# Will this change to a Trainium2 kernel pass its check?

The kernel runs 3 model parts in a row (internlm, longf, tinymoe) on the 8 cores of one Trainium2 chip. It is written with Tile and Bass and kept as a source tree under src/, which a build step joins into one file. The check builds it, runs it in the instruction-level simulator with the race detector on, and compares the outputs with a reference. The source before the change passes.

## The change

~~~diff
--- a/src/common/consts.py
+++ b/src/common/consts.py
@@ -19,6 +19,8 @@
         self.owned = area.take("owned", [P, PAD + ROWS + PAD], BF16, "load-out")
         nc.gpsimd.memset(self.ident[:], 1.0)
         keep(nc, self.ident[:], -1, ALU.is_equal, 0, 1, 0.0)
+        nc.gpsimd.memset(self.owned[:], 0.0)
+        self.spread_owners(self.owned[:, PAD : PAD + ROWS])
         nc.gpsimd.memset(self.upto[:], 0.0)
         keep(nc, self.upto[:], -1, ALU.is_ge, 0, 1, MASKED)
         nc.gpsimd.memset(self.half[:], -0.5)
@@ -26,8 +28,6 @@
         keep(nc, self.eighth[:], -1, ALU.is_equal, 0, 1, 0.0)
     def late(self):
         self.nc.gpsimd.memset(self.one[:], 1.0)
-        self.nc.gpsimd.memset(self.owned[:], 0.0)
-        self.spread_owners(self.owned[:, PAD : PAD + ROWS])
         self.nc.gpsimd.memset(self.since[:], 0.0)
         keep(self.nc, self.since[:], 1, ALU.is_ge, 0, -1, MASKED)
     def spread_owners(self, out):
--- a/src/internlm/attention.py
+++ b/src/internlm/attention.py
@@ -24,11 +24,11 @@
 def weigh(k, plan, i):
     begin_weights(k, plan, i)
     end_weights(k, plan, i)
-def flip_weights(k, plan, i):
+def flip_weights(k, plan, i, engines=("dve", "act")):
     count = i + 1
     turned = plan.weightsT.take()
-    turns = k.pairs if count == TILES else k.turns
-    for g, engine in enumerate(("dve", "act")):
+    turns = k.flips if count == TILES else k.turns
+    for g, engine in enumerate(engines):
         bank = turns.take("turn", [P, count, P], BF16)
         flip(k.nc, bank, [plan.weighted[i][g][:, j, :] for j in range(count)], k.consts.ident)
         copy(k.nc, engine, turned[:, :count, g, :], bank[:])
--- a/src/internlm/output.py
+++ b/src/internlm/output.py
@@ -12,14 +12,15 @@
     return plan.y_far[:, i * FAR_COLUMNS : (i + 1) * FAR_COLUMNS]
 def own_first(plan):
     return plan.y_far[:, TILES * FAR_COLUMNS :]
-def project_near(k, link, plan, i):
+def project_near(k, plan, i):
     out = project_columns(k, k.outputs, plan, i, plan.w_near, plan.x_near[:, i, :])
     if i == 0:
         copy(k.nc, "act", own_first(plan), out[:])
         return
-    y = plan.y.take()
-    copy(k.nc, "dve", y[:], out[:])
-    link.gather(plan.y_near[i][:], y[:], "R t c -> S t R c")
+    plan.own[i] = plan.y.take()
+    copy(k.nc, "act" if i == TILES - 1 else "dve", plan.own[i][:], out[:])
+def send_near(link, plan, i):
+    link.gather(plan.y_near[i][:], plan.own[i][:], "R t c -> S t R c")
 def project_far(k, plan, i):
     out = project_columns(k, k.far, plan, i, plan.w_far, plan.x_far[:, i, :])
     copy(k.nc, "act", own_far(plan, i), out[:])
--- a/src/internlm/plan.py
+++ b/src/internlm/plan.py
@@ -46,7 +46,7 @@
         self.weightsT = s.ring("weightsT", [P, TILES, QUERIES, P], BF16, 1, "attn1")
         self.small = s.ring("small", [P, 4, QUERIES], F32, 4, "attn1")
         self.mix = s.ring("mix", [P, QUERIES, P], BF16, 3, "attn1")
-        self.scaled, self.flipped, self.projected, self.heads, self.scored, self.weighted = {}, {}, {}, {}, {}, {}
+        self.scaled, self.flipped, self.projected, self.heads, self.scored, self.weighted, self.own = {}, {}, {}, {}, {}, {}, {}
     def angles_of(self, i):
         part = next(n for n, tiles in enumerate(ANGLE_PARTS) if i in tiles)
         return [t[:, i - ANGLE_PARTS[part][0], :] for t in self.angles[part]]
--- a/src/longf/plan.py
+++ b/src/longf/plan.py
@@ -22,12 +22,13 @@
         self.weightsT = s.ring("weights2T", [P, 3, P], BF16, 4, "attn2-crit2")
         self.small = s.ring("small2", [P, 4, HEADS], F32, 4, "attn2-crit2")
         self.v = s.take("v2", [P, TILES, HEADS * HEAD], BF16, "attn2-crit2")
+        self.qk = s.ring("qk2", [P, 2 * HEADS * HEAD], BF16, 2, "attn2-crit2")
         self.qkT = s.take("qk2T", [P, 2, TOKENS], BF16, "attn2-crit2")
         s = k.area(WORK, WORK_END - 1760)
         self.mix = s.take("mix2", [P, TOKENS], BF16, "attn2-ffn2")
         self.mix_all = s.take("mix2_all", [P, CORES, OWN], BF16, "attn2-ffn2")
         self.near_wide = s.ring("near_wide", [NEAR, WIDTH], BF16, 1, "crit2")
-        self.scored, self.weighted, self.flipped = {}, {}, {}
+        self.scored, self.weighted, self.flipped, self.projected = {}, {}, {}, {}
     def _near(self, k):
         s = k.area(LATE, LATE + 24_576)
         self.xT = s.ring("x2T", [P, STEPS, P], BF16, 2, "attn2-crit2")
--- a/src/longf/qkv.py
+++ b/src/longf/qkv.py
@@ -1,13 +1,26 @@
 from src.common.evac import copy
-from src.common.pe import chain
-from src.common.types import F32, P
-from src.longf.config import HEAD, HEADS, ROW_QKV, ROWS, SCALE, STEPS
+from src.common.pe import chain, flip
+from src.common.types import ALU, BF16, F32, P
+from src.longf.config import HEAD, HEADS, QKV, ROW_QKV, ROWS, SCALE, STEPS
 WIDE = HEADS * HEAD
 QUERY, KEY, VALUE = range(3)
 def columns(which):
     return slice(which * WIDE, (which + 1) * WIDE)
-def project(k, plan, j, *parts):
-    out, ones = k.sums.take("qkv2", [P, len(parts), P], F32), k.consts.row(ROW_QKV, ROWS, P)
+def project(k, plan, j):
+    out = k.sums.take("qkv2", [P, QKV], F32)
+    bias = (k.consts.row(ROW_QKV, ROWS, P), plan.rows[:, 0:QKV])
+    chain(k.nc, out[:], [bias, *((plan.flipped[j][:, s, :], plan.w_qkv[:, s, :]) for s in range(STEPS))])
+    plan.projected[j] = plan.qk.take()
+    copy(k.nc, "act", plan.projected[j][:], out[:, : 2 * WIDE])
+    copy(k.nc, "act", plan.v[:, j, :], out[:, columns(VALUE)])
+def flip_heads(k, plan, j):
+    bank = k.flips.take("flip", [P, 2, P], BF16)
+    flip(k.nc, bank, [plan.projected[j][:, columns(n)] for n in (QUERY, KEY)], k.consts.ident)
+    tokens = slice(j * P, (j + 1) * P)
+    k.nc.vector.tensor_single_scalar(plan.qkT[:, QUERY, tokens], bank[:, QUERY, :], SCALE, ALU.mult)
+    copy(k.nc, "dve", plan.qkT[:, KEY, tokens], bank[:, KEY, :])
+def project_flipped(k, plan, j, *parts):
+    out, ones, tokens = k.sums.take("qkv2", [P, len(parts), P], F32), k.consts.row(ROW_QKV, ROWS, P), slice(j * P, (j + 1) * P)
     for n, which in enumerate(parts):
         bias, w = plan.rows[:, columns(which)], plan.w_qkv[:, :, columns(which)]
         steps = [(plan.flipped[j][:, s, :], w[:, s, :]) for s in range(STEPS)]
@@ -17,7 +30,7 @@
         if which == VALUE:
             copy(k.nc, "act", plan.v[:, j, :], out[:, n, :])
         elif which == KEY:
-            copy(k.nc, "dve", plan.qkT[:, KEY, j * P : (j + 1) * P], out[:, n, :])
+            copy(k.nc, "dve", plan.qkT[:, KEY, tokens], out[:, n, :])
         else:
-            k.nc.scalar.mul(plan.qkT[:, QUERY, j * P : (j + 1) * P], out[:, n, :], SCALE)
+            k.nc.scalar.mul(plan.qkT[:, QUERY, tokens], out[:, n, :], SCALE)
 
--- a/src/schedule.py
+++ b/src/schedule.py
@@ -61,9 +61,10 @@
             "weigh": lambda i: attention1.weigh(k, p, i),
             "begin_weights": lambda i: attention1.begin_weights(k, p, i),
             "end_weights": lambda i: attention1.end_weights(k, p, i),
-            "flip_weights": lambda i: attention1.flip_weights(k, p, i),
+            "flip_weights": lambda i, *engines: attention1.flip_weights(k, p, i, engines or ("dve", "act")),
             "mix": lambda i: attention1.mix_values(k, self.link, p, i),
-            "near_out": lambda i: output1.project_near(k, self.link, p, i),
+            "near_out": lambda i: output1.project_near(k, p, i),
+            "send_near": lambda i: output1.send_near(self.link, p, i),
             "far_out": lambda i: output1.project_far(k, p, i),
             "send_far": lambda: output1.send_far(self.link, p),
             "store_near": lambda *tiles: output1.store_near(k, p, tiles),
@@ -116,7 +117,10 @@
             "flip_rows": lambda: params2.flip_rows(k, p),
             "spread_norm": lambda n: own.spread_norm(k, p, n),
             "flip2": lambda j: tokens2.flip_tokens(k, p, self.one, j),
-            "project2": lambda j, *parts: qkv2.project(k, p, j, *parts or (qkv2.KEY, qkv2.QUERY, qkv2.VALUE)),
+            "project2": lambda j: qkv2.project(k, p, j),
+            "flip_heads2": lambda j: qkv2.flip_heads(k, p, j),
+            "keys2": lambda j: qkv2.project_flipped(k, p, j, qkv2.KEY, qkv2.VALUE),
+            "queries2": lambda j: qkv2.project_flipped(k, p, j, qkv2.QUERY),
             "links": lambda n: (near_links, last_links)[n](),
             "load_heads": lambda: self.load(loads2.head_loads(k, p, self.pool_core)),
             "load_biases": lambda: self.load(loads2.bias_loads(k, p, self.core)),
--- a/src/score.py
+++ b/src/score.py
@@ -19,6 +19,10 @@
 begin_weights = step("begin_weights")
 end_weights = step("end_weights")
 near_out = step("near_out")
+send_near = step("send_near")
+flip_heads2 = step("flip_heads2")
+keys2 = step("keys2")
+queries2 = step("queries2")
 far_out = step("far_out")
 send_far = step("send_far")
 store_near = step("store_near")
@@ -69,17 +73,19 @@
     project(2, 3), turn(2), stats(4), late_consts(),
     project(3, 0), flip_heads(2), flip_weights(1), project(3, 1), mix(1), weigh(2), flip(4), project(3, 2), project(3, 3),
     turn(3), flip_weights(2), project(4, 0), flip_heads(3), mix(2), weigh(3), project(4, 1), project(4, 2), project(4, 3),
-    flip_weights(3), turn(4), mix(3), near_out(1), flip_heads(4), begin_weights(4), near_out(2), end_weights(4), wake(20), near_out(3),
+    flip_weights(3), turn(4), mix(3), near_out(1), send_near(1), flip_heads(4), begin_weights(4), near_out(2), send_near(2), end_weights(4),
+    warm(1), near_out(3), send_near(3),
 )
 CROSSING = (
-    links(0), near_consts(), flip2(0), project2(0), mark(1), load_lift(0, 0, after=1), flip2(1), project2(1), flip2(2), project2(2, 1, 2),
+    links(0), near_consts(), flip2(0), project2(0), flip2(1), flip_heads2(0), project2(1), mark(1), load_lift(0, 0, after=1), flip2(2),
+    flip_heads2(1), keys2(2),
 )
 LONGF = (
-    near_attend(0), flip_weights(4), near_attend(1), near(0), mix(4), near_attend(2), near_attend(3),
-    project2(2, 0), flip_rows(), weigh2(0), mark(2), load_lift(0, 1, after=2), load_lift(1, after=2), near_out(4), wake(8),
-    near(1), far_out(3), near(2), far_out(2), near(3), near(4), wake(8), near(5), near(6),
-    flip2(3), project2(3), load_small(), wake(8),
-    near(7), near(8), mark_sent(3), load_lower(0, after=3), load_lift(2), merge_gains(), weigh2(1), far_out(4), far_out(0), near_out(0),
+    near_attend(0), near_attend(1), near(0), flip_weights(4, "act", "act"), warm(1), near_attend(2), near_attend(3), mix(4),
+    queries2(2), flip_rows(), weigh2(0), mark(2), load_lift(0, 1, after=2), load_lift(1, after=2), warm(1),
+    near(1), near_out(4), far_out(3), near(2), send_near(4), near(3), near(4), wake(8), near(5), near(6),
+    flip2(3), project2(3), load_small(), flip_heads2(3), warm(1),
+    near(7), far_out(2), near(8), mark_sent(3), load_lower(0, after=3), load_lift(2), merge_gains(), weigh2(1), far_out(4), far_out(0), near_out(0),
     load_own(),
 )
 TINYMOE = (
~~~

## Review

The change moves the owned constants earlier, splits near_out from send_near, reroutes flips to k.flips and adds a ring qk2. How does src/schedule.py dispatch these steps, and what links does it create?

~~~text
$ cat -n src/schedule.py | sed -n '1,80p'
1	from contextlib import ExitStack
2	from src import score
3	from src.common.exchange import exchange
4	from src.common.pe import keep_warm
5	from src.common.program import Program
6	from src.common.types import ENGINE, F32, P
7	from src.internlm import attention as attention1
8	from src.internlm import loads as loads1
9	from src.internlm import output as output1
10	from src.internlm import qkv as qkv1
11	from src.internlm import tokens as tokens1
12	from src.internlm.config import STEPS as STEPS1
13	from src.internlm.config import TILES as TILES1
14	from src.internlm.plan import Plan as Plan1
15	from src.longf import attention as attention2
16	from src.longf import loads as loads2
17	from src.longf import near, own
18	from src.longf import params as params2
19	from src.longf import qkv as qkv2
20	from src.longf import tokens as tokens2
21	from src.longf.plan import Plan as Plan2
22	from src.tinymoe import experts as experts3
23	from src.tinymoe import loads as loads3
24	from src.tinymoe import output as output3
25	from src.tinymoe import tokens as tokens3
26	from src.tinymoe.pipeline import Pipeline
27	from src.tinymoe.plan import Plan as Plan3
28	QUARTER = STEPS1 // 4
29	LATER_SENDS = 13
30	class Schedule:
31	    def __init__(self, k):
32	        self.k = k
33	        self.one, self.two, self.three = Plan1(k), Plan2(k), Plan3(k)
34	        self.links = ExitStack()
35	        self.link = self.mark = None
36	        self.steps = self.internlm() | self.longf() | self.tinymoe()
37	    def connect(self, outs, sends, stream=None, spare=0):
38	        self.links.close()
39	        self.link = self.links.enter_context(exchange(self.k.tc, outs, sends, stream, spare))
40	    def play(self, steps):
41	        for step in steps:
42	            self.mark = step.after
43	            self.steps[step.name](*step.numbers)
44	    def load(self, loads):
45	        self.k.stream.load(loads, self.mark)
46	    def begin(self):
47	        self.load(loads1.first_loads(self.k, self.one))
48	        self.core, self.pool_core = self.k.nc.sync.partition_id(), self.k.nc.gpsimd.partition_id()
49	        self.connect([t[:] for t in self.one.mix_all[:-1] + [self.one.y_near[i] for i in (1, 2, 3)]], 2 * TILES1 - 3, spare=LATER_SENDS)
50	    def internlm(self):
51	        k, p = self.k, self.one
52	        return {
53	            "load_w_o": lambda: self.load(loads1.output_loads(k, p, self.pool_core)),
54	            "stats": lambda i: tokens1.statistics(k, p, i, self.pool_core),
55	            "flip": lambda i: tokens1.flip_tokens(k, p, i),
56	            "spread_gain": lambda: tokens1.spread_gain(k, p),
57	            "scale": lambda i: tokens1.scale_tokens(k, p, i),
58	            "project": lambda i, q: qkv1.project(k, p, i, range(q * QUARTER, (q + 1) * QUARTER)),
59	            "turn": lambda i: qkv1.turn_heads(k, p, i),
60	            "flip_heads": lambda i: qkv1.flip_heads(k, p, i),
61	            "weigh": lambda i: attention1.weigh(k, p, i),
62	            "begin_weights": lambda i: attention1.begin_weights(k, p, i),
63	            "end_weights": lambda i: attention1.end_weights(k, p, i),
64	            "flip_weights": lambda i: attention1.flip_weights(k, p, i),
65	            "mix": lambda i: attention1.mix_values(k, self.link, p, i),
66	            "near_out": lambda i: output1.project_near(k, self.link, p, i),
67	            "far_out": lambda i: output1.project_far(k, p, i),
68	            "send_far": lambda: output1.send_far(self.link, p),
69	            "store_near": lambda *tiles: output1.store_near(k, p, tiles),
70	            "store_far": lambda: output1.store_far(k, self.link, p),
71	        }
72	    def longf(self):
73	        k, p = self.k, self.two
74	        def near_links():
75	            arrivals = (p.near_mix_all, p.near_parts, p.near_out_rows, self.one.mix_all[-1], self.one.y_near[4])
76	            self.connect([t[:] for t in arrivals], 5, "near")
77	        def last_links():
78	            arrivals = (p.mix_all, p.midT_all, *p.parts, self.three.parts, self.three.y_all)
79	            self.connect([*(t[:] for t in arrivals), self.one.far[:, :, :]], 8, "last")
80	        group = attention2.near_group()
~~~

In the second half of src/schedule.py, how do wake, warm, mark, links and own act, and which tiles do they hold?

~~~text
$ cat -n src/schedule.py | sed -n '81,160p'
81	        tile = attention2.tile_group
82	        near_steps = (
83	            lambda: near.begin_projection(k, p, self.one),
84	            lambda: near.end_projection(k, p),
85	            lambda: near.norm_mid(k, p),
86	            lambda: near.flip_mid(k, p),
87	            lambda: near.lift(k, p),
88	            lambda: near.begin_lower(k, p),
89	            lambda: near.lower(k, self.link, p),
90	            lambda: near.sum_parts(k, p),
91	            lambda: near.norm_sums(k, self.link, p),
92	        )
93	        near_attention = (
94	            lambda: attention2.score_heads(k, p, group),
95	            lambda: attention2.soften(k, p, group),
96	            lambda: attention2.flip_weights(k, p, group),
97	            lambda: (attention2.mix_values(k, p, group, p.near_mix[:]), attention2.gather_near(self.link, p)),
98	        )
99	        own_steps = (
100	            lambda: attention2.scatter_own(self.link, p),
101	            lambda: own.project(k, p),
102	            lambda: own.gather_mid(k, self.link, p),
103	            lambda: own.scatter_parts(self.link, p, 0),
104	            lambda: own.scatter_parts(self.link, p, 1),
105	            lambda: own.finish(k, p),
106	            lambda: own.send(self.link, p),
107	        )
108	        return {
109	            "mark": lambda n: k.marks.pass_by(k.nc.tensor, n),
110	            "mark_sent": lambda n: k.marks.pass_by(k.nc.gpsimd, n),
111	            "hold_sends": lambda n: k.marks.hold_sends(n),
112	            "late_consts": lambda: k.consts.late(),
113	            "wake": lambda n: keep_warm(k.nc, k.flips.take("warm", [P, P], F32)[:], k.consts.ident[:], n),
114	            "warm": lambda n, bank=0: keep_warm(k.nc, k.arena.psum("warm", [P, 512], F32, bank)[:], p.w_o[:, 0, 0:512], 2 * n),
115	            "near_consts": lambda: near.constants(k, p),
116	            "flip_rows": lambda: params2.flip_rows(k, p),
117	            "spread_norm": lambda n: own.spread_norm(k, p, n),
118	            "flip2": lambda j: tokens2.flip_tokens(k, p, self.one, j),
119	            "project2": lambda j, *parts: qkv2.project(k, p, j, *parts or (qkv2.KEY, qkv2.QUERY, qkv2.VALUE)),
120	            "links": lambda n: (near_links, last_links)[n](),
121	            "load_heads": lambda: self.load(loads2.head_loads(k, p, self.pool_core)),
122	            "load_biases": lambda: self.load(loads2.bias_loads(k, p, self.core)),
123	            "load_rows": lambda: self.load(loads2.row_loads(k, p)),
124	            "load_own": lambda: loads2.load_own_rows(k, p, self.one),
125	            "weigh2": lambda j: attention2.weigh(k, p, tile(j)),
126	            "flip_weights2": lambda j: attention2.flip_weights(k, p, tile(j)),
127	            "mix2": lambda j: attention2.mix_values(k, p, tile(j), attention2.owned(p, j)),
128	            "near_attend": lambda n: near_attention[n](),
129	            "near": lambda n: near_steps[n](),
130	            "own": lambda n: own_steps[n](),
131	            "own_lift": lambda f: own.lift(k, p, f),
132	            "own_lower": lambda j: [own.lower(k, p, j, h) for h in range(2)],
133	        }
134	    def tinymoe(self):
135	        k, p = self.k, self.three
136	        sums, hidden = {}, {}
137	        def lift(x, *quarters):
138	            for quarter in quarters or range(4):
139	                experts3.lift(k, p, x, quarter, sums.setdefault(x, []))
140	        def gate(x):
141	            hidden[x] = experts3.gate(k, p, x, sums[x])
142	        pipeline = Pipeline(k.tc)
143	        def step(x):
144	            hidden[x] = pipeline.step(k, p, x, hidden[x - 1], self.sums)
145	        def lower(x):
146	            if x == 0:
147	                self.sums = experts3.output_banks(k)
148	            experts3.lower(k, p, x, hidden[x], self.sums)
149	        last_steps = (
150	            lambda: (output3.partial(k, p, self.sums), output3.scatter(self.link, p)),
151	            lambda: output3.finish(k, self.link, p, self.two.near_owners[:]),
152	            lambda: self.link.collect(
153	                [self.two.landed, p.landed],
154	                lambda: (own.store_output(k, self.two), output3.store(k, p)),
155	                ENGINE.SP,
156	                ENGINE.Activation,
157	            ),
158	        )
159	        return {
160	            "load_small": lambda: self.load(loads3.small_loads(k, p)),
~~~

Lines 113 and 114 show wake using k.flips while warm takes bank 0 straight from k.arena.psum and reads w_o of the longf plan. Hazards: warm's bank and w_o, qk2 bytes, the earlier owned, delayed sends, deeper use of k.flips. Where does src/longf/plan.py place w_o and the neighbours of qk2?

~~~text
$ cat -n src/longf/plan.py | sed -n '1,80p'
1	from src.common.arena import D
2	from src.common.memory import BIASES, EARLY, GATHERED, LATE, PARTS, WEIGHTS2, WORK, WORK_END, X_OWN, Y_ALL
3	from src.common.types import BF16, CORES, F32, P
4	from src.longf.config import HALF, HEAD, HEADS, HIDDEN_STEPS, NEAR, NEAR_OWN, NEAR_TILES, OWN, QKV, ROWS, STEPS, TILES, TOKENS, WIDTH
5	class Plan:
6	    def __init__(self, k):
7	        a = k.arena
8	        s = k.area(WEIGHTS2, X_OWN)
9	        self.w_qkv = s.take("w2_qkv", [P, STEPS, QKV], BF16, "load-attn2")
10	        self.w_o = s.take("w2_o", [P, STEPS, WIDTH], BF16, "load-ffn2")
11	        self.w_up = s.take("w2_up", [P, STEPS, HIDDEN_STEPS * P], BF16, "load-ffn2")
12	        self.w_down = s.take("w2_down", [P, HIDDEN_STEPS, WIDTH], BF16, "load-ffn2")
13	        s = k.area(BIASES, WORK)
14	        self.rows = s.take("rows", [ROWS, WIDTH], BF16, "load-ffn2")
15	        self.b_up = s.take("b_up", [HIDDEN_STEPS, P], BF16, "load-ffn2")
16	        self._attention(k)
17	        self._near(k)
18	        self._own(k)
19	    def _attention(self, k):
20	        s = k.area(EARLY, LATE)
21	        self.weights = s.ring("weights2", [P, 3, P], BF16, 4, "attn2-crit2")
22	        self.weightsT = s.ring("weights2T", [P, 3, P], BF16, 4, "attn2-crit2")
23	        self.small = s.ring("small2", [P, 4, HEADS], F32, 4, "attn2-crit2")
24	        self.v = s.take("v2", [P, TILES, HEADS * HEAD], BF16, "attn2-crit2")
25	        self.qkT = s.take("qk2T", [P, 2, TOKENS], BF16, "attn2-crit2")
26	        s = k.area(WORK, WORK_END - 1760)
27	        self.mix = s.take("mix2", [P, TOKENS], BF16, "attn2-ffn2")
28	        self.mix_all = s.take("mix2_all", [P, CORES, OWN], BF16, "attn2-ffn2")
29	        self.near_wide = s.ring("near_wide", [NEAR, WIDTH], BF16, 1, "crit2")
30	        self.scored, self.weighted, self.flipped = {}, {}, {}
31	    def _near(self, k):
32	        s = k.area(LATE, LATE + 24_576)
33	        self.xT = s.ring("x2T", [P, STEPS, P], BF16, 2, "attn2-crit2")
34	        self.near_mix = s.take("near_mix", [P, NEAR], BF16, "attn2-crit2")
35	        self.near_mix_all = s.take("near_mix_all", [P, CORES, NEAR], BF16, "attn2-crit2")
36	        self.near_mask = s.take("near_mask", [NEAR, NEAR_TILES * P], BF16, "attn2-crit2")
37	        self.picks = [s.take("pick", [P, NEAR], BF16, "attn2-crit2") for _ in range(2)]
38	        self.near_hidden = s.take("near_hidden", [P, HIDDEN_STEPS, NEAR], BF16, "crit2")
39	        self.near_midT = s.take("near_midT", [P, STEPS, NEAR], BF16, "crit2")
40	        self.near_parts = s.take("near_parts", [NEAR, WIDTH], BF16, "attn2-crit2")
41	        self.near_rows = s.take("near_rows", [NEAR_OWN, WIDTH], BF16, "crit2")
42	        self.near_out_rows = s.take("near_out_rows", [NEAR, WIDTH], BF16, "attn2-crit2")
43	        s = k.area(D + 1536, D + 3520)
44	        self.near_owners = s.take("near_owners", [NEAR, NEAR_OWN], BF16, "attn2-out")
45	        self.norms = s.take("norms", [P, 2, HALF], BF16, "attn2-ffn2")
46	        self.params = s.take("params", [P, 2 * STEPS + 1, 8], F32, "attn2-ffn2")
47	        s = k.area(WORK_END - 1760, WORK_END)
48	        self.scratch = s.ring("scratch2", [P, 24], F32, 2, "crit2-ffn2")
49	    def _own(self, k):
50	        s = k.area(X_OWN, Y_ALL)
51	        self.midT = s.take("mid2T", [P, STEPS, OWN], BF16, "ffn2")
52	        s = k.area(WEIGHTS2, WEIGHTS2 + 4608)
53	        self.hidden = s.take("hidden2", [P, HIDDEN_STEPS, TOKENS], BF16, "ffn2-out")
54	        self.wide = s.take("wide2", [P, HALF], BF16, "ffn2-out")
55	        self.y = s.take("y2", [P, HALF], BF16, "ffn2-out")
56	        s = k.area(WEIGHTS2 + 4608, WEIGHTS2 + 13_824)
57	        self.part = s.take("part2", [P, TILES, WIDTH], BF16, "moe")
58	        s = k.area(GATHERED + 12_288, GATHERED + 20_480)
59	        self.midT_all = s.take("mid2T_all", [P, CORES, STEPS, OWN], BF16, "attn2-ffn2")
60	        self.x_own = s.take("x2_own", [P, HALF], BF16, "attn2-ffn2")
61	        s = k.area(PARTS, BIASES)
62	        self.parts = [s.take("parts2", [P, TILES // 2, WIDTH], BF16, "ffn2") for _ in range(TILES // 2)]
~~~

src/longf/plan.py gives w_o the life load-ffn2 and puts weights2, weights2T, small2, v2 and qk2T between EARLY and LATE. src/schedule.py imports src/common/program.py at line 5. Which banks do flips, pairs, wide, mixes, sums, outputs and far use?

~~~text
$ cat -n src/common/program.py | sed -n '1,60p'
1	from src.common.arena import END, SMALL, Area, Arena, Banks
2	from src.common.consts import Consts
3	from src.common.order import Marks
4	from src.common.stream import Stream
5	CONSTANTS_END = SMALL + 1312
6	class Program:
7	    def __init__(self, tc, ins, outs, stack):
8	        self.tc, self.nc, self.ins, self.outs = tc, tc.nc, ins, outs
9	        self.arena = Arena(tc, stack)
10	        self.consts = Consts(self.nc, Area(self.arena, SMALL, CONSTANTS_END))
11	        self.marks = Marks(tc)
12	        self.stream = Stream(tc, self.marks)
13	        self.flips = Banks(self.arena, [0, 1])
14	        self.spread = Banks(self.arena, [2, 3, 4, 5])
15	        self.pairs = Banks(self.arena, [2, 3])
16	        self.wide = Banks(self.arena, [2, 3, 4, 5], width=2)
17	        self.turns = Banks(self.arena, [5, 4])
18	        self.mixes = Banks(self.arena, [5])
19	        self.heads = Banks(self.arena, [6, 7])
20	        self.outputs = Banks(self.arena, [7])
21	        self.far = Banks(self.arena, [6, 7])
22	        self.near = Banks(self.arena, [2, 3])
23	        self.scores = Banks(self.arena, [4, 5, 0, 1, 4, 5, 4, 5, 4, 5])
24	        self.sums = Banks(self.arena, [6, 7])
25	        self.lifts = Banks(self.arena, [2, 3, 4, 5])
26	        self.lone = Banks(self.arena, [0])
27	        self.own = Banks(self.arena, [0, 4, 5])
28	    def area(self, start=CONSTANTS_END, end=END):
29	        return Area(self.arena, start, end)
~~~

The addresses EARLY, LATE, WORK, WEIGHTS2 and X_OWN that src/longf/plan.py imports were not shown there. Which offsets does src/common/memory.py give them, and how much room lies between EARLY and LATE for qk2?

~~~text
$ cat -n src/common/memory.py | sed -n '1,60p'
1	from src.common.arena import C, D, END
2	from src.common.program import CONSTANTS_END
3	WEIGHTS2 = CONSTANTS_END
4	X_OWN = WEIGHTS2 + 23_040
5	Y_ALL = X_OWN + 2560
6	PARTS = Y_ALL + 8192
7	BIASES = PARTS + 6144 + 1024
8	WORK = BIASES + 1792
9	WORK_END = END
10	EARLY = C
11	LATE = C + 12_288
12	GATHERED = D + 8192
~~~

LATE lies 12288 past EARLY (memory.py lines 10 and 11). What does src/internlm/plan.py place in EARLY to LATE, and with which lives?

~~~text
$ cat -n src/internlm/plan.py | sed -n '1,60p'
1	from src.common.arena import A, B, C, D, Ring
2	from src.common.memory import GATHERED, WORK, WORK_END, X_OWN, Y_ALL
3	from src.common.types import BF16, CORES, F32, P
4	from src.internlm.config import ANGLE_PARTS, CHUNKS, FAR_COLUMNS, HEAD, NEAR_COLUMNS, PACK, QUERIES, STEPS, TILES, TURNED, WEIGHTS, WIDTH
5	class Plan:
6	    def __init__(self, k):
7	        a = k.arena
8	        tiles = range(TILES)
9	        self.x = [a.sbuf("x", [P, WIDTH], BF16, C + 4096 * i, "load-attn1") for i in tiles]
10	        size, at, self.w = STEPS // CHUNKS, C + 20_480, []
11	        for c in range(CHUNKS):
12	            self.w.append([])
13	            for name, width in WEIGHTS:
14	                self.w[c].append(a.sbuf(name, [P, size, width], BF16, at, "load-attn1"))
15	                at += size * width * 2
16	        self.xT = Ring(a, "xT", [P, STEPS, P], BF16, D, 2, "attn1")
17	        self.mix_all = [a.sbuf("mix_all", [P, CORES, QUERIES, P], BF16, GATHERED + 4096 * i, "load-proj1") for i in tiles]
18	        s = k.area(D + 28_672, D + 36_864)
19	        self.w_near = s.take("w_near", [P, CORES, QUERIES, NEAR_COLUMNS], BF16, "load-proj1")
20	        self.w_far = s.take("w_far", [P, CORES, QUERIES, FAR_COLUMNS], BF16, "load-proj1")
21	        self.y = Ring(a, "y", [P, NEAR_COLUMNS], BF16, B + 24_576, 3, "proj1-attn2")
22	        s = k.area(X_OWN, Y_ALL)
23	        self.x_near = s.take("x_near", [P, TILES, NEAR_COLUMNS], BF16, "load-proj1")
24	        self.x_far = s.take("x_far", [P, TILES, FAR_COLUMNS], BF16, "load-proj1")
25	        self.y_near = {
26	            i: a.sbuf("y_near", [P, CORES, NEAR_COLUMNS], BF16, Y_ALL + 1536 * (i - 1), "load-attn2") for i in tiles if i
27	        }
28	        self.y_far = a.sbuf("y_far", [P, PACK], BF16, Y_ALL + 6144, "load-attn2")
29	        self.far = k.nc.dram_tensor("far", [CORES, P, PACK], BF16)
30	        self.junk = Ring(a, "junk", [P, WIDTH], BF16, A + 24_576, 1, "load-attn1")
31	        self.xg = Ring(a, "xg", [P, WIDTH], BF16, A + 28_672, 2, "load-attn1")
32	        self.gain = a.sbuf("gain", [P, WIDTH], BF16, B + 25_600, "load-attn1")
33	        self.gain_row = a.sbuf("gain_row", [1, WIDTH], BF16, B + 29_696, "load")
34	        s = k.area(WORK, WORK_END)
35	        self.angles = [
36	            [s.take(name, [P, len(part), HEAD // 2], BF16, "load-attn1") for name in ("cos", "sin")] for part in ANGLE_PARTS
37	        ]
38	        self.root = s.take("root", [P, TILES], F32, "load-attn1")
39	        self.mean_square = s.take("mean_square", [P, TILES], F32, "load-attn1")
40	        self.raw = s.ring("raw", [P, TURNED, HEAD], BF16, 1, "attn1")
41	        self.qk = s.ring("qk", [P, TURNED, HEAD], BF16, 1, "attn1")
42	        self.part = s.ring("part", [P, 2, TURNED, HEAD], BF16, 1, "attn1")
43	        self.qkT = s.take("qkT", [P, TILES, TURNED, P], BF16, "attn1")
44	        self.v = s.take("v", [P, TILES, HEAD], BF16, "attn1")
45	        self.weights = s.ring("weights", [P, TILES, P], BF16, 2, "attn1")
46	        self.weightsT = s.ring("weightsT", [P, TILES, QUERIES, P], BF16, 1, "attn1")
47	        self.small = s.ring("small", [P, 4, QUERIES], F32, 4, "attn1")
48	        self.mix = s.ring("mix", [P, QUERIES, P], BF16, 3, "attn1")
49	        self.scaled, self.flipped, self.projected, self.heads, self.scored, self.weighted = {}, {}, {}, {}, {}, {}
50	    def angles_of(self, i):
51	        part = next(n for n, tiles in enumerate(ANGLE_PARTS) if i in tiles)
52	        return [t[:, i - ANGLE_PARTS[part][0], :] for t in self.angles[part]]
~~~

Marks are consumed by the stream that Schedule.load calls with self.mark. How does src/common/stream.py issue loads, on which queue, and what orders a load against the first reader?

~~~text
$ cat -n src/common/stream.py | sed -n '1,80p'
1	from dataclasses import dataclass
2	from itertools import cycle, groupby
3	from typing import Any
4	@dataclass(frozen=True)
5	class Load:
6	    tile: Any
7	    out: Any
8	    src: Any
9	    queue: str = "sync"
10	class Stream:
11	    def __init__(self, tc, marks, ring=12, soft=3):
12	        self.tc, self.nc, self.marks, self.count = tc, tc.nc, marks, 0
13	        self.hard = cycle([tc.alloc_semaphore(f"stream_{n}") for n in range(ring)])
14	        self.soft = cycle([tc.alloc_semaphore(f"soft_{n}") for n in range(soft)])
15	    def load(self, loads, mark=None):
16	        for _, group in groupby(loads, key=lambda load: id(load.tile)):
17	            group = [(next(self.soft if load.queue == "gpsimd" else self.hard), load) for load in group]
18	            self.count += 1
19	            with self.tc.tile_critical(name=f"load_{self.count}", done={(sem, 16): [load.tile] for sem, load in group}):
20	                if mark is not None:
21	                    self.marks.hold(getattr(self.nc, group[0][1].queue), mark)
22	                for sem, load in group:
23	                    getattr(self.nc, load.queue).dma_start(out=load.out, in_=load.src).then_inc(sem, 16)
~~~

The near and tile attention share k.scores with banks 0 and 1, which flip_weights(4), flip_heads2 and warm may now hit. Which banks does src/longf/attention.py take in each near_attend step, and when is each last read?

~~~text
$ cat -n src/longf/attention.py | sed -n '1,80p'
1	from dataclasses import dataclass
2	from src.common.evac import copy
3	from src.common.pe import chain, flip
4	from src.common.softmax import softmax
5	from src.common.types import BF16, CORES, F32, P
6	from src.longf.config import HEAD, HEADS, NEAR, NEAR_TILES, TILES
7	@dataclass(frozen=True)
8	class Group:
9	    queries: slice
10	    count: int
11	    keys: range
12	def near_group():
13	    return Group(slice(1, 2 * NEAR, 2), NEAR, range(NEAR_TILES))
14	def tile_group(j):
15	    return Group(slice(j * P, (j + 1) * P), P, range(max(0, j - 1), min(TILES, j + 2)))
16	def masks(k, plan, group):
17	    if group.count == NEAR:
18	        return [(0, plan.near_mask)]
19	    own = group.queries.start // P
20	    return [(n * P, k.consts.since if key < own else k.consts.upto) for n, key in enumerate(group.keys) if key != own]
21	def score(k, plan, group, h):
22	    width = len(group.keys) * P
23	    out = k.scores.take("score2", [group.count, width], F32)
24	    mine = slice(h * HEAD, (h + 1) * HEAD)
25	    keys = plan.qkT[mine, 1, group.keys[0] * P : (group.keys[-1] + 1) * P]
26	    for n, (at, mask) in enumerate(masks(k, plan, group)):
27	        lhsT = k.consts.ident[: group.count, : group.count]
28	        k.nc.tensor.matmul(out[:, at : at + mask.shape[-1]], lhsT=lhsT, rhs=mask[:], start=n == 0, stop=False, skip_group_check=True)
29	    k.nc.tensor.matmul(out[:], lhsT=plan.qkT[mine, 0, group.queries], rhs=keys, start=False, stop=True, skip_group_check=True)
30	    return out
31	def score_heads(k, plan, group):
32	    plan.scored[group] = [score(k, plan, group, h)[:] for h in range(HEADS)]
33	def soften(k, plan, group):
34	    tiles = plan.weighted[group] = [plan.weights.take() for _ in range(HEADS)]
35	    flat = [t[: group.count].rearrange("t j r -> t (j r)")[:, : len(group.keys) * P] for t in tiles]
36	    softmax(k.nc, flat, plan.scored[group], 1.0, plan.small.take()[: group.count])
37	def weigh(k, plan, group):
38	    score_heads(k, plan, group)
39	    soften(k, plan, group)
40	def flip_weights(k, plan, group):
41	    turned = []
42	    for h, engine in enumerate(("dve", "act")):
43	        bank = k.flips.take("flip", [P, len(group.keys), group.count], BF16)
44	        weights = plan.weighted[group][h]
45	        flip(k.nc, bank, [weights[: group.count, n, :] for n in range(len(group.keys))], k.consts.ident)
46	        turned.append(plan.weightsT.take())
47	        copy(k.nc, engine, turned[h][:, : len(group.keys), : group.count], bank[:])
48	    plan.weighted[group] = turned
49	def mix_values(k, plan, group, out):
50	    sums = k.sums.take("mix2", [P, group.count], F32)
51	    for h in range(HEADS):
52	        turned = plan.weighted[group][h]
53	        pairs = [(plan.v[:, key, h * HEAD : (h + 1) * HEAD], turned[:, n, : group.count]) for n, key in enumerate(group.keys)]
54	        chain(k.nc, sums[h * HEAD : (h + 1) * HEAD, :], pairs)
55	    copy(k.nc, "act", out, sums[:] if group.count == NEAR else sums[:].rearrange("e (s t) -> e s t", s=CORES))
56	def owned(plan, j):
57	    return plan.mix[:].rearrange("e (s j t) -> e s j t", s=CORES, j=TILES)[:, :, j, :]
58	def gather_near(link, plan):
59	    link.gather(plan.near_mix_all[:], plan.near_mix[:], "R e t -> S e R t")
60	def scatter_own(link, plan):
61	    link.scatter(plan.mix_all[:], plan.mix[:], "R e (S t) -> S e R t")
~~~

The near steps now run around flip_weights(4), near_out(4) and send_near(4). Which banks does src/longf/near.py hold from begin_projection to end_projection and from begin_lower to lower, and what does it send?

~~~text
$ cat -n src/longf/near.py | sed -n '1,80p'
1	from src.common import rows
2	from src.common.consts import MASKED, keep
3	from src.common.evac import copy
4	from src.common.norms import row_stats, scale_and_shift, standardize
5	from src.common.pe import chain, cut, flip
6	from src.common.types import ALU, BF16, F32, FN, P
7	from src.longf.config import EPS, HALF, HIDDEN_STEPS, NEAR, NEAR_OWN, ROW_DOWN, ROW_O, ROWS, STEPS, WIDTH, WINDOW, WORKERS
8	from src.longf.params import norm_of
9	from src.longf.tokens import rows_of
10	HALVES = (slice(0, HALF), slice(HALF, WIDTH))
11	def constants(k, plan):
12	    nc = k.nc
13	    for n, pick in enumerate(plan.picks):
14	        nc.gpsimd.memset(pick[:], 1.0)
15	        keep(nc, pick[:], -2, ALU.is_equal, n * P - 1, 1, 0.0)
16	    nc.gpsimd.memset(plan.near_mask[:], 0.0)
17	    keep(nc, plan.near_mask[:], 1, ALU.is_ge, WINDOW - 1, -2, MASKED)
18	    keep(nc, plan.near_mask[:], -1, ALU.is_ge, WINDOW + 1, 2, MASKED)
19	    k.consts.spread_owners(plan.near_owners[:])
20	def half_tiles(k, name, count=NEAR):
21	    return [k.near.take(name, [count, HALF], F32) for _ in range(2)]
22	def wide_chain(k, out, pairs, start, stop, halves=(0, 1)):
23	    for h in halves:
24	        chain(k.nc, out[h][:], [(lhsT, rhs[:, HALVES[h]]) for lhsT, rhs in pairs], start=start, stop=stop)
25	def begin_projection(k, plan, before):
26	    out = plan.near_out = half_tiles(k, "near_out")
27	    bias = (k.consts.row(ROW_O, ROWS, NEAR), plan.rows[:])
28	    wide_chain(k, out, [bias, *((pick[:], rows_of(before, n)) for n, pick in enumerate(plan.picks))], True, False)
29	def end_projection(k, plan):
30	    wide_chain(k, plan.near_out, [(plan.near_mix_all[:, r, :], plan.w_o[:, r, :]) for r in range(WORKERS)], False, True)
31	def norm_rows(k, plan, out, sums):
32	    count, halves = out.shape[0], [t[:] for t in sums]
33	    scratch = plan.scratch.take()[:count]
34	    row_stats(k.nc, scratch[:, 12:14], halves, scratch[:, 0:12])
35	    standardize(k.nc, [out[:, half] for half in HALVES], halves, scratch[:, 12:14], EPS, scratch[:, 14:17], k.consts.half[:count, :])
36	def norm_mid(k, plan):
37	    plan.near_mid = plan.near_wide.take()
38	    norm_rows(k, plan, plan.near_mid[:], plan.near_out)
39	def flip_mid(k, plan):
40	    for h, engine in enumerate(("act", "dve")):
41	        bank = k.flips.take("flip", [P, STEPS // 2, NEAR], BF16)
42	        flip(k.nc, bank, cut(plan.near_mid[:, HALVES[h]]), k.consts.ident)
43	        for n in range(STEPS // 2):
44	            s = h * STEPS // 2 + n
45	            gain, bias = norm_of(plan, "a", s)
46	            scale_and_shift(k.nc, engine, plan.near_midT[:, s, :], bank[:, n, :], gain, bias)
47	def lift(k, plan):
48	    bank = k.sums.take("near_hidden", [P, HIDDEN_STEPS, NEAR], F32)
49	    ones = k.consts.ident[0:HIDDEN_STEPS, 0:HIDDEN_STEPS].unsqueeze(2).to_broadcast([HIDDEN_STEPS, HIDDEN_STEPS, NEAR])
50	    k.nc.tensor.matmul(bank[:], lhsT=plan.b_up[:], rhs=ones, start=True, stop=False)
51	    for f in range(HIDDEN_STEPS):
52	        pairs = [(plan.w_up[:, s, f * P : (f + 1) * P], plan.near_midT[:, s, :]) for s in range(STEPS)]
53	        chain(k.nc, bank[:, f, :], pairs, start=False, stop=f == HIDDEN_STEPS - 1)
54	    k.nc.scalar.activation(plan.near_hidden[:], bank[:], FN.Gelu_apprx_tanh)
55	def begin_lower(k, plan):
56	    out = plan.near_down = half_tiles(k, "near_down")
57	    wide_chain(k, out, [(k.consts.row(ROW_DOWN, ROWS, NEAR, k.consts.eighth), plan.rows[:])], True, False)
58	    for s in range(STEPS):
59	        h, n = divmod(s, STEPS // 2)
60	        chain(k.nc, out[h][:, n * P : (n + 1) * P], [(plan.near_midT[:, s, :], k.consts.eighth[:])], start=False, stop=False)
61	def lower(k, link, plan):
62	    pairs = [(plan.near_hidden[:, f, :], plan.w_down[:, f, :]) for f in range(HIDDEN_STEPS)]
63	    part = plan.near_wide.take()
64	    for h, engine in enumerate(("act", "dve")):
65	        wide_chain(k, plan.near_down, pairs, False, True, [h])
66	        copy(k.nc, engine, part[:, HALVES[h]], plan.near_down[h][:])
67	    rows.scatter(link, plan.near_parts[:], part[:])
68	def sum_parts(k, plan):
69	    plan.near_sums = half_tiles(k, "near_sum", NEAR_OWN)
70	    wide_chain(k, plan.near_sums, [(plan.near_owners[:], plan.near_parts[:])], True, True)
71	def norm_sums(k, link, plan):
72	    norm_rows(k, plan, plan.near_rows[:], plan.near_sums)
73	    rows.gather(link, plan.near_out_rows[:], plan.near_rows[:])
~~~

Every PSUM tile read in those two files is evacuated in its own step except near_out, near_down and near_sum on banks 2 and 3 and the near scores on 4 and 5. What does spread_owners in src/common/consts.py read and write, and does it need a constant that was set only in late?

~~~text
$ cat -n src/common/consts.py | sed -n '1,60p'
1	from src.common.types import ALU, BF16, CORES, F32, FREE, P
2	MASKED = -(2.0**100)
3	ROWS = P // CORES
4	TILES = 4
5	PAD = (TILES - 1) * ROWS
6	def keep(nc, tile, columns, compare, base, step, fill):
7	    nc.gpsimd.affine_select(
8	        out=tile, in_=tile, pattern=[[columns, tile.shape[-1]]], compare_op=compare, fill=fill, base=base, channel_multiplier=step
9	    )
10	class Consts:
11	    def __init__(self, nc, area):
12	        self.nc = nc
13	        self.ident = area.take("ident", [P, P], BF16, "load-out")
14	        self.one = area.take("one", [P, 1], BF16, "load-out")
15	        self.upto = area.take("upto", [P, P], BF16, "load-out")
16	        self.since = area.take("since", [P, P], BF16, "load-out")
17	        self.half = area.take("half", [P, 1], F32, "load-out")
18	        self.eighth = area.take("eighth", [P, P], BF16, "load-out")
19	        self.owned = area.take("owned", [P, PAD + ROWS + PAD], BF16, "load-out")
20	        nc.gpsimd.memset(self.ident[:], 1.0)
21	        keep(nc, self.ident[:], -1, ALU.is_equal, 0, 1, 0.0)
22	        nc.gpsimd.memset(self.upto[:], 0.0)
23	        keep(nc, self.upto[:], -1, ALU.is_ge, 0, 1, MASKED)
24	        nc.gpsimd.memset(self.half[:], -0.5)
25	        nc.gpsimd.memset(self.eighth[:], 1.0 / CORES)
26	        keep(nc, self.eighth[:], -1, ALU.is_equal, 0, 1, 0.0)
27	    def late(self):
28	        self.nc.gpsimd.memset(self.one[:], 1.0)
29	        self.nc.gpsimd.memset(self.owned[:], 0.0)
30	        self.spread_owners(self.owned[:, PAD : PAD + ROWS])
31	        self.nc.gpsimd.memset(self.since[:], 0.0)
32	        keep(self.nc, self.since[:], 1, ALU.is_ge, 0, -1, MASKED)
33	    def spread_owners(self, out):
34	        rows = out.shape[-1]
35	        blocks = self.ident[: CORES * rows, : CORES * rows].rearrange("p (r t) -> p t r", t=rows)
36	        self.nc.vector.reduce_max(out, blocks, axis=FREE)
37	    def owners(self, tile):
38	        first = PAD - ROWS * tile
39	        return self.owned[:, first : first + ROWS * TILES]
40	    def row(self, which, rows, width, matrix=None):
41	        return (matrix or self.ident)[0:rows, which : which + 1].to_broadcast([rows, width])
~~~

Line 36 of src/common/consts.py reads ident alone, which lines 20 and 21 write, so the earlier owned needs nothing from late. Sizes of qk2, small2 and qk2T depend on HEADS, HEAD and TOKENS, which src/longf/plan.py imports, and rows_of and head columns decide what flip2 and queries2 read. Which values and slices do src/longf/config.py, tokens.py and params.py give?

~~~text
$ grep -rnE '^[A-Z_0-9, ]+ = |rows_of|return |range\(|k\.(one|consts)|take\(' src/longf
src/longf/params.py:3:BLOCKS = 2 * STEPS + 1
src/longf/params.py:6:    return slice(at + n % 2, at + 2 * P, 2)
src/longf/params.py:8:    bank = k.flips.take("flip", [P, BLOCKS, 8], BF16)
src/longf/params.py:9:    blocks = [slice(at, at + P) for at in range(0, WIDTH, P)] + [pair_columns(n) for n in range(STEPS)]
src/longf/params.py:11:        k.nc.tensor.transpose(bank[:, n, 0:ROWS], plan.rows[:, columns], k.consts.ident[:ROWS, :ROWS])
src/longf/params.py:12:    k.nc.tensor.transpose(bank[:, BLOCKS - 1, 0:HIDDEN_STEPS], plan.b_up[:], k.consts.ident[:HIDDEN_STEPS, :HIDDEN_STEPS])
src/longf/params.py:17:    return [plan.params[:, s + STEPS * pairs, row : row + 1] for row in rows]
src/longf/params.py:19:    return plan.params[:, BLOCKS - 1, f : f + 1]
src/longf/tokens.py:5:def rows_of(before, j):
src/longf/tokens.py:6:    return before.y_near[FIRST_TILE + j][:].rearrange("t r c -> t (r c)")
src/longf/tokens.py:8:    plan.flipped[j] = plan.xT.take()
src/longf/tokens.py:9:    blocks, half = cut(rows_of(before, j)), STEPS // 2
src/longf/tokens.py:11:        bank, mine = k.flips.take("flip", [P, half, P], BF16), slice(h * half, (h + 1) * half)
src/longf/tokens.py:12:        flip(k.nc, bank, blocks[mine], k.consts.ident)
src/longf/config.py:1:TOKENS = 512
src/longf/config.py:2:WIDTH = 768
src/longf/config.py:3:TILES = TOKENS // 128
src/longf/config.py:4:HEAD = 64
src/longf/config.py:5:HEADS = 2
src/longf/config.py:6:WORKERS = 6
src/longf/config.py:7:STEPS = WIDTH // 128
src/longf/config.py:8:QKV = 3 * HEADS * HEAD
src/longf/config.py:9:HIDDEN = 3072
src/longf/config.py:10:HIDDEN_STEPS = HIDDEN // 8 // 128
src/longf/config.py:11:OWN = TOKENS // 8
src/longf/config.py:12:ROWS_A_TILE = OWN // TILES
src/longf/config.py:13:HALF = WIDTH // 2
src/longf/config.py:14:SCALE = 0.125
src/longf/config.py:15:EPS = 1e-5
src/longf/config.py:16:WINDOW = 128
src/longf/config.py:17:FIRST_TILE = 1
src/longf/config.py:18:NEAR = 96
src/longf/config.py:19:NEAR_TILES = 3
src/longf/config.py:20:NEAR_OWN = NEAR // 8
src/longf/config.py:21:NORMS = ("g_a", "b_a", "g_m", "b_m")
src/longf/config.py:22:ROW_QKV, ROW_O, ROW_DOWN, ROW_NORMS = 0, 1, 2, 3
src/longf/config.py:23:ROWS = ROW_NORMS + len(NORMS)
src/longf/near.py:9:from src.longf.tokens import rows_of
src/longf/near.py:10:HALVES = (slice(0, HALF), slice(HALF, WIDTH))
src/longf/near.py:19:    k.consts.spread_owners(plan.near_owners[:])
(149 lines in all)
~~~

With the src/longf/plan.py sizes 3072, 3072, 128, 1024, plus 1024 and 2048, qk2T ends at C plus 10368. Which tiles and lives does src/tinymoe/plan.py place in EARLY to LATE and at B plus 24576?

~~~text
$ cat -n src/tinymoe/plan.py | sed -n '1,60p'
1	from src.common.arena import A, B, C, D
2	from src.common.memory import GATHERED, WORK, WORK_END
3	from src.common.types import BF16, F32, P
4	from src.tinymoe.config import EXPERTS, HIDDEN, HIDDEN_STEPS, SOURCE_WIDTH, STEPS, TOKENS, WIDTH
5	MATRIX = 12_288
6	PLACES = (
7	    (A, "attn1-moe", A + 2 * MATRIX, "attn2-moe"),
8	    (B, "load-moe", B + 2 * MATRIX, "crit2-moe"),
9	    (C + MATRIX, "ffn2-moe", C, "moe"),
10	    (A, "moe2", A + 2 * MATRIX, "moe2"),
11	    (B, "moe2", B + 2 * MATRIX, "moe2"),
12	)
13	class Plan:
14	    def __init__(self, k):
15	        a = k.arena
16	        self.gate, self.up, self.down = [], [], []
17	        for lift, lift_life, lower, lower_life in PLACES:
18	            self.gate.append(a.sbuf("gate", [P, STEPS, HIDDEN], BF16, lift, lift_life))
19	            self.up.append(a.sbuf("up", [P, STEPS, HIDDEN], BF16, lift + MATRIX, lift_life))
20	            self.down.append(a.sbuf("down", [P, HIDDEN_STEPS, WIDTH], BF16, lower, lower_life))
21	        s = k.area(WORK + 2048, WORK_END - 1760)
22	        self.gated = s.ring("gated", [P, HIDDEN_STEPS, TOKENS], F32, 2, "moe-moe2")
23	        self.lifted = s.ring("lifted", [P, HIDDEN_STEPS, TOKENS], F32, 2, "moe-moe2")
24	        self.hT = s.take("hT", [P, STEPS, TOKENS], BF16, "moe-moe2")
25	        self.root = s.take("root3", [P, TOKENS], F32, "moe-moe2")
26	        self.factor = s.take("factor", [P, EXPERTS, TOKENS], F32, "moe-moe2")
27	        source = SOURCE_WIDTH // P
28	        d = k.area(D + 3520, GATHERED)
29	        self.scale = d.take("scale3", [TOKENS, 1], F32, "moe")
30	        self.high = d.take("high", [TOKENS, 1], BF16, "moe")
31	        self.low = d.take("low", [TOKENS, 1], F32, "moe")
32	        self.scales = d.take("scales", [TOKENS, 2, TOKENS], BF16, "moe")
33	        self.yT = d.take("yT", [P, source, TOKENS], BF16, "moe-moe2")
34	        self.squares = d.take("squares", [P, source, TOKENS], BF16, "moe")
35	        self.hidden = k.area(D, D + 1536).ring("hidden3", [P, HIDDEN_STEPS, TOKENS], BF16, 2, "moe-moe2")
36	        self.gain_raw = s.take("gain3", [P, STEPS // 2, 2], BF16, "attn2-moe2")
37	        self.merged = s.take("merged", [P, 2, STEPS], F32, "attn2-moe2")
38	        self.gates = s.take("gates", [TOKENS, EXPERTS], BF16, "attn2-moe2")
39	        s = k.area(GATHERED, GATHERED + 10_240)
40	        self.parts = s.take("parts3", [TOKENS, WIDTH], BF16, "ffn2-out")
41	        self.y_all = s.take("y3_all", [TOKENS, WIDTH], BF16, "ffn2-out")
42	        self.part = a.sbuf("part3", [TOKENS, WIDTH], BF16, C, "moe2-out")
~~~

Lines 7 to 12 place down tiles at B plus 24576 no earlier than crit2, and C holds nothing of tinymoe before ffn2; so the moved qk2T clashes with none there. How Tile reuses done counts stayed unread, so that point remains open. Does the check accept the changed kernel, or does one of its sanitizers report a race?

## Verdict

1. The change fills owned earlier, splits near_out from its gather, adds qk2 transposes, moves mark(1) and replaces some wake steps by warm.
2. owned: consts.py lines 33 to 36 read ident, set at lines 20 and 21; nothing from late is needed.
3. Bytes: qk2 adds 1024, so qk2T ends at EARLY plus 10368, below LATE at 12288 (memory.py lines 10 and 11). tinymoe/plan.py line 9 takes C only in moe.
4. Banks: near.py lines 25 to 38 hold banks 2 and 3 from near(0) to near(2); flip_weights(4) now follows near(0), and k.flips puts it on 0 and 1. Each flips tile of near.py and longf/attention.py is read out within its step. Near scores use 4 and 5.
5. Sends: near_links still has five sends; send_near(4) precedes flip2(3), which reads y_near[4] (longf/tokens.py lines 5 to 12). Ring y has three slots, and send_near(1) precedes near_out(4).
6. Values: SCALE is 0.125, exact; near queries need tiles 0 and 1, transposed in CROSSING; keys2(2) gives the third key tile.
7. Open, and the heaviest risk: reuse of stream semaphores (stream.py lines 13 and 17) was not read in the library. warm reads w_o before mark(1), so its wait comes before the marked loads; likely harmless. Tile's ordering of overlapping tiles was also not read.

Forecast: passes.

## The check

~~~text
tile_stack_internlm_longf_tinymoe.py: 40 modules, 1550 lines
Relative error of output 0 in the simulator: 3.708e-03
Relative error of output 1 in the simulator: 6.815e-03
Relative error of output 2 in the simulator: 7.680e-03
1 passed
~~~

## What the pass rests on

The check passed, so no sanitizer reported a race; how done counts are reused was still not shown. Safety likely rests most on flip_weights(4) using k.flips while near_out holds banks 2 and 3. What does the library say of a new tile at an offset whose older tile is still to be used?

~~~text
$ grep -rnE 'offset: int|at an offset|same offset|share bytes|waiting for tile slot|tile slot|still in use|released' lib/concourse/tile_rust.pyi
(library or docs, not printed)
~~~

The lines printed earlier are from before the change. How does flip_weights in src/internlm/attention.py now choose its banks and engines?

~~~text
$ cat -n src/internlm/attention.py | sed -n '24,44p'
24	def weigh(k, plan, i):
25	    begin_weights(k, plan, i)
26	    end_weights(k, plan, i)
27	def flip_weights(k, plan, i, engines=("dve", "act")):
28	    count = i + 1
29	    turned = plan.weightsT.take()
30	    turns = k.flips if count == TILES else k.turns
31	    for g, engine in enumerate(engines):
32	        bank = turns.take("turn", [P, count, P], BF16)
33	        flip(k.nc, bank, [plan.weighted[i][g][:, j, :] for j in range(count)], k.consts.ident)
34	        copy(k.nc, engine, turned[:, :count, g, :], bank[:])
35	    plan.weighted[i] = turned
36	def mix_values(k, link, plan, i):
37	    out = (k.sums if i == TILES - 1 else k.mixes).take("mix", [HEAD, QUERIES, P], F32)
38	    chain(k.nc, out[:], [(plan.v[:, j, :], plan.weighted[i][:, j]) for j in range(i + 1)])
39	    mix = plan.mix.take()
40	    copy(k.nc, "act", mix[:], out[:])
41	    link.gather(plan.mix_all[i][:], mix[:], "R e g t -> S e R g t")
~~~

Line 30 holds the bank choice in one place; the stub list pointed to tile_rust.pyi line 128 for an offset argument but did not state the rule. Which documentation lines say how tiles placed by offset wait for an overlapping tile, and what a later use of the older tile does?

~~~text
$ grep -rnE 'pool\.tile\(.*offset|offset=N|potentially conflicting|waiting for tile slot|older tile|earlier tile' docs
(library or docs, not printed)
~~~

The stub for tile takes the offset as well and may state the rule. What do the lines around tile_rust.pyi line 111 say of the overlap of tiles at fixed offsets?

~~~text
$ cat -n lib/concourse/tile_rust.pyi | sed -n '95,174p'
(library or docs, not printed)
~~~

The grep pointed to docs/trainium-docs/programming-models/02-tile.md lines 48 to 56 for tiles placed by offset. Does that passage say what happens when the older tile is used again after the newer one was written?

~~~text
$ cat -n docs/trainium-docs/programming-models/02-tile.md | sed -n '46,70p'
(library or docs, not printed)
~~~

Line 48 states, for tiles placed with offset=, that the first write to a tile is held back until every tile written before it on those bytes has been used for the last time. This patch puts flip_weights(4) back on k.pairs, after near(0). Does the build refuse the cycle, or does the run reach the simulator?

The choice of k.flips, banks 0 and 1, for flip_weights(4) keeps its transposes off banks 2 and 3. Since the change it stands after near(0), which opens the near_out accumulation on those two banks; near(1) adds to it and near(2) reads it last. With k.pairs the first transpose must wait for the last use of near_out, while near(1) and its matmuls stand behind that transpose in traced order on the tensor engine. This should be a cycle of waits at the build.

~~~diff
--- a/src/internlm/attention.py
+++ b/src/internlm/attention.py
@@ -27,7 +27,7 @@
 def flip_weights(k, plan, i, engines=("dve", "act")):
     count = i + 1
     turned = plan.weightsT.take()
-    turns = k.flips if count == TILES else k.turns
+    turns = k.pairs if count == TILES else k.turns
     for g, engine in enumerate(engines):
         bank = turns.take("turn", [P, count, P], BF16)
         flip(k.nc, bank, [plan.weighted[i][g][:, j, :] for j in range(count)], k.consts.ident)
~~~

A deadlock at the build is likely: Tile's scheduler should report a tile named turn waiting for its slot on bank 2 or 3, held by near_out, whose later matmuls stand behind it; the simulator should not start.

~~~text
tile_stack_internlm_longf_tinymoe.py: 40 modules, 1550 lines
E   concourse.bass_interp.DeadlockException: Deadlock detected!
E   Tile turn_236_1211 (needed by I-1212, InstMatmult from src/common/pe.py:10) is waiting for a slot of tag 'turn_236' (without tag= or offset=, a tile's tag is its name) of pool 'banks' (bufs=1); live tiles on the bytes of that tag's free slots: near_out_233_1202.
E   If tiles on the same bytes must be live at the same time, give one of them other bytes, for example with offset= or a larger ring window.
Core 0 deadlocked waiting for tile slot turn_236_1211 (space=PSUM, bytes=262144, tag=Some("turn_236_banks_100")) in I-1212
(cores stuck: [0]; every core's waits and its program are in check.log)
1 failed
~~~

## Why

In the changed score, flip_weights(4) stands between near(0), which opens near_out (src/longf/near.py) on banks 2 and 3, and near(1) and near(2), which add to it and read it. In src/internlm/attention.py its turn tiles now come from k.flips, banks 0 and 1. With only that line back on k.pairs, banks 2 and 3, the build deadlocked: turn_236_1211 waited for a slot while near_out_233_1202, which later steps still had to finish, was live on its bytes. This run isolates the bank choice; qk2, send_near and the moved owned were not tested apart. The transposes of flip_weights(4) held on banks 2 and 3 in the source before the change, where they preceded near(0); between near(0) and near(1) they held on banks 0 and 1 and deadlocked on 2 and 3.

Read before the verdict: src/schedule.py:1-80, src/schedule.py:81-160, src/longf/plan.py:1-80, src/common/program.py:1-60, src/common/memory.py:1-60, src/internlm/plan.py:1-60, src/common/stream.py:1-80, src/longf/attention.py:1-80, src/longf/near.py:1-80, src/common/consts.py:1-60, src/tinymoe/plan.py:1-60.
